# Will this change to a Trainium2 kernel pass its check?

The kernel runs 3 model parts in a row (falcon3, mt5d, qwen306) on the 8 cores of one Trainium2 chip. It is written with Tile and Bass and kept as a source tree under src/, which a build step joins into one file. The check builds it, runs it in the instruction-level simulator with the race detector on, and compares the outputs with a reference. The source before the change passes.

## The change

~~~diff
--- a/src/common/consts.py
+++ b/src/common/consts.py
@@ -52,7 +52,7 @@
         self.rows_in = b.close()
     def load_core(self, k):
         b = k.batch[2]
-        b.load(self.core, self.core[:], self.table[ds(k.pool.partition_id(), 1), :, :].rearrange("c p n -> (c p) n"))
+        b.load(self.core, self.core[:], self.table[ds(k.rank, 1), :, :].rearrange("c p n -> (c p) n"))
         self.core_in = b.close()
     def make(self, k):
         line, g, v = k.G, k.pool, k.dve
--- a/src/common/exchange.py
+++ b/src/common/exchange.py
@@ -13,14 +13,19 @@
         self.block = k.tc.collective(replica_groups=[list(range(8))], sems=sems, shared_outs=shared)
         self.cc = self.block.__enter__()
         self.free = list(self.cc.sems)
-    def send(self, dst, src, block, **pattern):
+    def send(self, dst, src, late, **pattern):
         sem = self.free.pop(0)
-        inc = self.cc.remote_dma_broadcast_einops(dst, src, remote_sem=sem, **pattern)
+        arrival = sem, self.cc.remote_dma_broadcast_einops(dst, src, remote_sem=sem, **pattern), dst
+        if late:
+            return arrival
+        self.arrive(arrival)
+    def arrive(self, arrival, block=False):
+        sem, inc, dst = arrival
         self.cc.wait_inc(sem, inc, acquire=[dst], block_collective=block)
-    def gather(self, dst, src, pattern, block=False):
-        self.send(dst, src, block, repeat=pattern)
-    def scatter(self, dst, src, pattern, block=False):
-        self.send(dst, src, block, rearrange=pattern)
+    def gather(self, dst, src, pattern, late=False):
+        return self.send(dst, src, late, repeat=pattern)
+    def scatter(self, dst, src, pattern):
+        self.send(dst, src, False, rearrange=pattern)
     def to_first(self, dst, slot, src):
         sem = self.free.pop(0)
         for arm in self.tc.SwitchCoreId([mybir.EngineType.Pool], n=ARMS):
--- a/src/falcon3/ffn.py
+++ b/src/falcon3/ffn.py
@@ -13,14 +13,14 @@
         k.P.wait(*rows)
         rows.append(norms.across(k, p.rbc[:, 128 * t:128 * t + 128], p.small[:, 12 + t:13 + t], p.diag2, k.bank[7], t, p.factors_in))
     return rows
-def gate_up(k, m, group, which=(0, 1)):
+def gate_up(k, m, t, group, which=(0, 1)):
     p = k.f
     for i in which:
         w = (p.gate, p.up)[i][group]
-        out = k.bank[m][:, 256 * i:256 * i + 256].rearrange("p (t n) -> p t n", n=128)
+        out = k.bank[m][:, 256 * i + 128 * t:256 * i + 128 * t + 128]
         for j in range(4 * group, 4 * group + 4):
-            x = p.x1_all[:, :, j // 2, 128 * (j % 2):128 * (j % 2) + 128]
-            mm = k.pe.matmul(out, w[:, j % 4, 128 * m:128 * m + 128], x, start=i == 0 and j == 0, stop=j == 15, skip_group_check=True)
+            mm = k.pe.matmul(out, w[:, j % 4, 128 * m:128 * m + 128], p.x1_all[t][:, j // 2, 128 * (j % 2):128 * (j % 2) + 128],
+                             start=i == 0 and j == 0 and t == 0, stop=j == 15, skip_group_check=True)
     return mm
 def unit(k, m, full):
     p = k.f
@@ -36,25 +36,32 @@
     p = k.f
     k.V.wait(act_in)
     return k.V.up(k.dve.tensor_tensor(p.hid[:, m, :], p.act[m % 2][:], p.glu[m % 2][:, 1, :], ALU.mult))
-def run(k, behind):
+def start(k, t):
+    p = k.f
+    k.P.wait(*p.ffn_in[0])
+    for m in range(7):
+        mm = gate_up(k, m, t, 0)
+    k.P.up(mm)
+def finish(k, behind):
     p, acts = k.f, []
     p.hid_in, p.bank_free = [], {}
-    for group in range(2):
-        for i in range(2):
-            k.P.wait(p.ffn_in[group][i])
-            for m in range(7):
-                gate_up(k, m, group, (i,))
-        if group == 0:
-            factor_columns(k)
+    factor_columns(k)
+    for i in range(2):
+        k.P.wait(p.ffn_in[1][i])
+        for m in range(7):
+            for t in range(2):
+                gate_up(k, m, t, 1, (i,))
     p.rows = factor_rows(k)
     behind()
     k.P.wait(*p.rows)
     for group in range(2):
-        gate_up(k, 7, group)
+        for t in range(2):
+            gate_up(k, 7, t, group)
     for group in (2, 3):
         k.P.wait(*p.ffn_in[group])
         for m in range(8):
-            mm = gate_up(k, m, group)
+            gate_up(k, m, 0, group)
+            mm = gate_up(k, m, 1, group)
             if group == 3:
                 acts.append(unit(k, m, k.P.up(mm)))
                 if m:
--- a/src/falcon3/front.py
+++ b/src/falcon3/front.py
@@ -1,6 +1,6 @@
 from src.common import norms
 from src.common.arena import BF16
-from src.common.kernel import ACT, ALU, ds
+from src.common.kernel import ACT, ALU
 from src.common.warm import warm
 from src.falcon3.config import DIM
 def transpose_x(k):
@@ -28,9 +28,10 @@
 def own_x(k):
     p = k.f
     b = k.bank[3].bitcast(BF16)
+    k.P.wait(k.c.core_in)
     for m in range(2):
         for t in range(2):
-            full = k.pe.transpose(b[:, 256 * m + 128 * t:256 * m + 128 * t + 128], p.x_rows[:, t, ds(k.rank * 256 + m, 128, 2)], k.c.ident[:])
+            full = k.pe.transpose(b[:, 256 * m + 128 * t:256 * m + 128 * t + 128], p.x_own[:, t, m::2], k.c.ident[:])
     k.A.wait(k.P.up(full))
     p.own_done = k.A.up(k.act.copy(p.x_ownT[:], b[:, 0:512].rearrange("p (m n) -> p m n", m=2)))
 def token_factors(k):
--- a/src/falcon3/load.py
+++ b/src/falcon3/load.py
@@ -1,7 +1,11 @@
+from src.common.kernel import ds
 def x(k):
     p = k.f
     src = k.ins["falcon3_x"].rearrange("(t p) d -> p t d", p=128)
     p.x_in = [k.w.load(p.x_rows, p.x_rows[:, t, :], src[:, t, :]) for t in range(2)]
+def own_x(k):
+    src = k.ins["falcon3_x"].rearrange("(t p) d -> p t d", p=128)
+    k.batch[2].load(k.f.x_own, k.f.x_own[:], src[:, :, ds(k.rank * 256, 256)])
 def paired(k, tensor, name, lo, hi):
     src = k.ins[name].rearrange("(c p m) n -> p c (m n)", p=128, m=2)
     dst = tensor.rearrange("p (c m) n -> p c (m n)", m=2)
--- a/src/falcon3/plan.py
+++ b/src/falcon3/plan.py
@@ -15,7 +15,7 @@
         self.down = a.region("C").take("f_down", [128, 8, 2048], BF16, (F_FRONT, M_QKV))
         E = a.region("E")
         self.mix_all = [E.take(f"f_mix_all{t}", [128, 8, 256], BF16, (F_ATT, F_WO2)) for t in range(2)]
-        self.x1_all = E.take("f_x1_all", [128, 2, 8, 256], BF16, (F_WO, F_FFN2))
+        self.x1_all = [E.take(f"f_x1_all{t}", [128, 8, 256], BF16, (F_WO, F_FFN2)) for t in range(2)]
         self.x1_own = E.take("f_x1_own", [128, 8, 64], BF16, (F_WO2, M_SELF))
         self.ssq_all = E.take("f_ssq_all", [8, 256], F32, (F_WO, F_FFN))
         E = a.region("E", 0)
@@ -45,6 +45,7 @@
         T = a.region("S", 17, 4)
         self.p = [T.take(f"f_p{t}", [128, 256], BF16, (F_ATT, F_ATT)) for t in range(2)]
         self.pT = [T.take(f"f_pT{t}", [128, 2, 128], BF16, (F_ATT, F_ATT)) for t in range(2)]
+        self.x_own = a.region("S", 19).take("f_x_own", [128, 2, 256], BF16, EARLY)
         self.hid = a.region("S", 0).take("f_hid", [128, 8, 256], BF16, (F_FFN, M_QKV))
         self.act = [a.region("S", 4 + 3 * t).take(f"f_act{t}", [128, 256], F32, (F_FFN, F_FFN2)) for t in range(2)]
         self.glu = [a.region("S", 16 + 2 * t).take(f"f_glu{t}", [128, 2, 256], F32, (F_FFN, F_FFN2)) for t in range(2)]
--- a/src/falcon3/wo.py
+++ b/src/falcon3/wo.py
@@ -36,7 +36,7 @@
             last = k.pool.tensor_copy(dst[:, m, s:s + n // w, at:at + w], src)
     k.G.up(last)
 def send(k, t):
-    k.x.gather(k.f.x1_all[:, t], k.f.x1g[t][:], "R p f -> S p R f")
+    k.x.gather(k.f.x1_all[t][:], k.f.x1g[t][:], "R p f -> S p R f")
 def send_squares(k):
     k.x.gather(k.f.ssq_all[:], k.f.ssq[:], "R p f -> S (R p) f")
 def send_residual(k):
--- a/src/mt5d/load.py
+++ b/src/mt5d/load.py
@@ -13,14 +13,15 @@
     p.w_in["mem"] = [k.w.load(p.mem, p.mem[:, 0, :], ins["mt5d_mem"][0:128, :]),
                      k.w.load(p.mem, p.mem[0:32, 1, :], ins["mt5d_mem"][128:160, :])]
     paired(k, "wck", "w_ck")
+def values(k):
     paired(k, "wcv", "w_cv")
 def first(k, names):
     for n in names:
         paired(k, "w" + n, "w_" + n, 3)
 def second(k):
     plain(k, "wo", "w_o", 3)
+    paired(k, "wcq", "w_cq", 3)
 def third(k):
-    paired(k, "wcq", "w_cq", 3)
     plain(k, "wco", "w_co", 3)
     paired(k, "gate", "w_gate")
     paired(k, "up", "w_up")
--- a/src/mt5d/memory.py
+++ b/src/mt5d/memory.py
@@ -10,7 +10,7 @@
             full = k.pe.transpose(b[:, n * j:n * j + n], p.mem[0:n, t, pairs(j)], c.ident[0:n, 0:n])
         line.wait(k.P.up(full))
         p.memT_in.append(line.up(copy(p.memT[:, :, 128 * t:128 * t + n], b[:, 0:6 * n].rearrange("p (j n) -> p j n", j=6))))
-def project(k):
+def project_keys(k):
     p = k.m
     k.P.wait(*p.memT_in, *p.w_in["wck"])
     b = k.bank[6]
@@ -20,6 +20,8 @@
                              start=m == 0 and j == 0, stop=j == 5, skip_group_check=True)
     k.V.wait(k.P.up(mm))
     k.V.up(k.dve.tensor_copy(p.ck[:], b[:, 0:480].rearrange("p (m n) -> p m n", m=3)))
+def project_values(k):
+    p = k.m
     k.P.wait(*p.w_in["wcv"])
     for t, n, dst, bank in ((0, 128, p.cv, 7), (1, 32, p.cv2, 5)):
         b = k.bank[bank]
@@ -27,9 +29,11 @@
             mm = k.pe.matmul(b[0:n, 0:384], p.memT[:, j, 128 * t:128 * t + n], p.wcv[:, j, :], start=j == 0, stop=j == 5)
         k.A.wait(k.P.up(mm))
         k.A.up(k.act.copy(dst[:], b[0:n, 0:384]))
-def send(k):
+def send_keys(k):
     p = k.m
     k.x.gather(p.ck_all[:], p.ck[:].rearrange("p m n -> p (m n)"), "R p f -> S p R f")
+def send_values(k):
+    p = k.m
     k.x.gather(p.cv_all[:], p.cv[:], "R p f -> S p R f")
     for u in range(2):
         k.x.gather(p.cv_tail[u][:], p.cv2[16 * u:16 * u + 16, :], "R p f -> S (R p) f")
--- a/src/mt5d/plan.py
+++ b/src/mt5d/plan.py
@@ -4,19 +4,18 @@
     def __init__(self, a):
         self.w_in = {}
         D = a.region("D")
-        early = (F_FRONT, F_ATT)
-        self.mem = D.take("m_mem", [128, 2, 768], BF16, early)
-        self.memT = D.take("m_memT", [128, 6, 160], BF16, early)
-        self.wck = D.take("m_wck", [128, 6, 384], BF16, early)
-        self.wcv = D.take("m_wcv", [128, 6, 384], BF16, early)
+        self.mem = D.take("m_mem", [128, 2, 768], BF16, (F_FRONT, F_ATT))
+        self.wck = D.take("m_wck", [128, 6, 384], BF16, (F_FRONT, F_ATT))
+        self.memT = D.take("m_memT", [128, 6, 160], BF16, (F_FRONT, M_QKV))
+        self.wcv = D.take("m_wcv", [128, 6, 384], BF16, (F_FFN, M_QKV))
         X = a.region("X")
-        self.ck = X.take("m_ck", [128, 3, 160], BF16, (F_ATT, F_FFN2))
-        self.cv = X.take("m_cv", [128, 384], BF16, (F_ATT, F_FFN2))
-        self.cv2 = X.take("m_cv2", [32, 384], BF16, (F_ATT, F_FFN2))
-        D = a.region("D")
-        self.ck_all = D.take("m_ck_all", [128, 8, 480], BF16, (F_FFN, M_CROSS))
-        self.cv_all = D.take("m_cv_all", [128, 8, 384], BF16, (F_FFN, M_CROSS))
-        self.cv_tail = [D.take(f"m_cv_tail{u}", [128, 384], BF16, (F_FFN, M_CROSS)) for u in range(2)]
+        self.ck = X.take("m_ck", [128, 3, 160], BF16, (F_ATT, M_SELF))
+        self.cv = X.take("m_cv", [128, 384], BF16, (M_QKV, M_SELF))
+        self.cv2 = X.take("m_cv2", [32, 384], BF16, (M_QKV, M_SELF))
+        self.ck_all = a.region("D").take("m_ck_all", [128, 8, 480], BF16, (M_QKV, M_CROSS))
+        C = a.region("C")
+        self.cv_all = C.take("m_cv_all", [128, 8, 384], BF16, (M_SELF, M_CROSS))
+        self.cv_tail = [C.take(f"m_cv_tail{u}", [128, 384], BF16, (M_SELF, M_CROSS)) for u in range(2)]
         A = a.region("A")
         for n, last in (("wq", M_QKV), ("wk", M_QKV), ("wv", M_QKV), ("wo", M_MID), ("wcq", M_MID)):
             setattr(self, n, A.take("m_" + n, [128, 6, 768], BF16, (F_FFN, last)))
--- a/src/mt5d/qkv.py
+++ b/src/mt5d/qkv.py
@@ -1,5 +1,6 @@
 from src.common.kernel import ACT, ALU
 from src.common.products import columns, plain
+from src.mt5d import memory
 def begin(k, y0):
     p = k.m
     src = k.f.y0T[:, 0:6, :]
@@ -34,8 +35,9 @@
 def send(k):
     p = k.m
     k.x.gather(p.k_all[:], p.k[:].rearrange("p i n -> p (i n)"), "R p f -> S p R f")
-    for u in range(2):
-        k.x.gather(p.v_all[u][:], p.v[12 * u:12 * u + 12, :], "R p f -> S (R p) f")
+    last = [k.x.gather(p.v_all[u][:], p.v[12 * u:12 * u + 12, :], "R p f -> S (R p) f", late=u == 1) for u in range(2)][1]
+    memory.send_keys(k)
+    k.x.arrive(last, block=True)
 def query(k, name, bank, factor=None, sums=None):
     p = k.m
     w = getattr(p, name)
--- a/src/qwen306/plan.py
+++ b/src/qwen306/plan.py
@@ -7,9 +7,8 @@
         self.v_past = B.take("q_v_past", [128, 16, 4, 128], BF16, (F_FFN2 + 1, Q_ATT))
         self.k_rows = B.take("q_k_rows", [128, 16, 4, 128], BF16, (F_FFN2 + 1, Q_QKV))
         self.kT = a.region("C", 16).take("q_kT", [128, 16, 512], BF16, (M_SELF, Q_ATT))
-        C = a.region("C")
-        self.gate = C.take("q_gate", [128, 8, 384], BF16, (M_SELF, Q_FFN))
-        self.up = C.take("q_up", [128, 8, 384], BF16, (M_SELF, Q_FFN))
+        self.gate = a.region("C", 8).take("q_gate", [128, 8, 384], BF16, (M_SELF, Q_FFN))
+        self.up = a.region("D", 7.5).take("q_up", [128, 8, 384], BF16, (M_SELF, Q_FFN))
         self.sum1 = a.region("X").take("q_sum1", [128, 8, 128], BF16, (M_CO, Q_OUT))
         self.sum2 = a.region("B0", 29.5).take("q_sum2", [128, 8, 128], BF16, (M_CO, Q_OUT))
         A = a.region("A")
--- a/src/schedule.py
+++ b/src/schedule.py
@@ -14,16 +14,19 @@
     p = k.f
     with Section(k):
         tables(k, LN_EXP)
-        k.rank = k.pe.partition_id()
         load.x(k)
         k.c.make(k)
         load.gain(k)
         load.turn_rows(k)
         k.c.load(k)
+        k.rank = k.pool.partition_id()
+        load.own_x(k)
         k.c.load_core(k)
         load.qkv(k)
+        k.w.depth = 6
         m_load.memory(k)
         load.wo(k)
+        load.gate_up(k, 0, "gate")
         k.c.make_rest(k)
         front.run(k, attention.start)
         front.own_x(k)
@@ -35,12 +38,13 @@
     attention.send(k, 1)
     with Section(k):
         memory.turn(k)
-        memory.project(k)
+        memory.project_keys(k)
+        warm(k, 4, 6)
     for t in range(2):
         with Section(k):
             if t == 0:
                 k.w.hold_sent(p.mix[1])
-                load.gate_up(k, 0, "gate")
+                load.gate_up(k, 0, "up")
             wo.run(k, t)
         wo.send(k, t)
     with Section(k):
@@ -51,12 +55,17 @@
     wo.send_residual(k)
     with Section(k):
         k.w.hold_sent(p.x1g[1])
-        load.gate_up(k, 0, "up")
-        for group in (1, 2, 3):
+        k.w.depth = 4
+        m_load.values(k)
+        load.gate_up(k, 1)
+        ffn.start(k, 0)
+    with Section(k):
+        ffn.start(k, 1)
+        for group in (2, 3):
             load.gate_up(k, group)
         load.down(k)
-        m_load.first(k, "k")
-        ffn.run(k, lambda: tables(k, SILU))
+        m_load.first(k, "kv")
+        ffn.finish(k, lambda: tables(k, SILU))
         down.first(k)
         down.product(k, (4, 5))
     down.send(k, 0)
@@ -64,7 +73,7 @@
     p = k.m
     with Section(k):
         k.w.hold_sent(k.f.part[0])
-        m_load.first(k, "vq")
+        m_load.first(k, "q")
         m_load.second(k)
         down.product(k, range(6, 13))
     with Section(k):
@@ -77,13 +86,14 @@
     with Section(k):
         qkv.keys_values(k, factor)
     qkv.send(k)
-    memory.send(k)
     with Section(k):
-        k.w.hold_sent(p.k)
+        memory.project_values(k)
+        qkv.query(k, "wq", 4, factor)
+        warm(k, 4, 6)
+    memory.send_values(k)
+    with Section(k):
+        k.w.hold_sent(p.ck)
         m_load.third(k)
-        qkv.query(k, "wq", 4, factor)
-        warm(k, 7, 6)
-    with Section(k):
         q_load.keys(k, 0, 8)
         q_load.front(k)
         m_attention.first(k)
@@ -110,7 +120,6 @@
         reduce.add_up(k, 1, 4, k.A)
         k.turner.run(k, 7, (5, 6, 7))
     with Section(k):
-        q_load.rest(k)
         m_ffn.run(k)
     m_ffn.send(k)
 def qwen306(k):
@@ -125,6 +134,8 @@
         reduce.rows(k, (4, 6))
     reduce.send(k)
     with Section(k):
+        k.w.hold_sent(k.m.part)
+        q_load.rest(k)
         q_qkv.take_x(k, 4)
         warm(k, 7, 4)
         q_qkv.turn(k, *q_qkv.project(k, 5))
@@ -166,7 +177,7 @@
     m.norm = Columns(k, m_config.TILES, m_config.COLS, m_config.DIM, m.sq, m.hg, m.r)
     q.norm = Columns(k, q_config.TILES, q_config.SEQ, q_config.DIM, q.sq, q.hg, q.r)
     k.turner = cache.Turner(k)
-    into = (*f.mix_all, f.x1_all, f.ssq_all, f.x1_own, *f.part_in, m.k_all, *m.v_all, m.ck_all, m.cv_all, *m.cv_tail, m.h_all, m.part_in, m.next_in, q.sum1, q.sum2)
+    into = (*f.mix_all, *f.x1_all, f.ssq_all, f.x1_own, *f.part_in, m.k_all, *m.v_all, m.ck_all, m.cv_all, *m.cv_tail, m.h_all, m.part_in, m.next_in, q.sum1, q.sum2)
     k.x = Exchange(k, 23, [t[:] for t in into] + [t[:, :] for t in (k.y0_all, k.y1_all)])
     with tc.manual_schedule():
         falcon3(k)
~~~

## Review

The change moves loads, sends, tiles and the rank register across many files, and src/schedule.py holds the order of all stages. Which sections, sends and loads stand in which order before the change, in lines 1 to 80?

~~~text
$ cat -n src/schedule.py | sed -n '1,80p'
1	from src.common.consts import Consts
2	from src.common.exchange import Exchange
3	from src.common.kernel import Kernel
4	from src.common.lines import Section
5	from src.common.norms import Columns
6	from src.common.warm import warm
7	from src.falcon3 import attention, down, ffn, front, load, plan, reduce, wo
8	from src.mt5d import attention as m_attention, config as m_config, cross, ffn as m_ffn, load as m_load, memory, out, plan as m_plan, qkv, reduce as m_reduce
9	from src.qwen306 import attention as q_attention, cache, config as q_config, ffn as q_ffn, load as q_load, plan as q_plan, qkv as q_qkv
10	LN_EXP, SILU, GELU = "natural_log_exp_and_others", "silu_and_others", "gelu_apprx_tanh_and_others"
11	def tables(k, name):
12	    k.act.preload_act_table_set(name)
13	def falcon3(k):
14	    p = k.f
15	    with Section(k):
16	        tables(k, LN_EXP)
17	        k.rank = k.pe.partition_id()
18	        load.x(k)
19	        k.c.make(k)
20	        load.gain(k)
21	        load.turn_rows(k)
22	        k.c.load(k)
23	        k.c.load_core(k)
24	        load.qkv(k)
25	        m_load.memory(k)
26	        load.wo(k)
27	        k.c.make_rest(k)
28	        front.run(k, attention.start)
29	        front.own_x(k)
30	        warm(k, 7, 2)
31	        attention.first(k)
32	    attention.send(k, 0)
33	    with Section(k):
34	        attention.second(k)
35	    attention.send(k, 1)
36	    with Section(k):
37	        memory.turn(k)
38	        memory.project(k)
39	    for t in range(2):
40	        with Section(k):
41	            if t == 0:
42	                k.w.hold_sent(p.mix[1])
43	                load.gate_up(k, 0, "gate")
44	            wo.run(k, t)
45	        wo.send(k, t)
46	    with Section(k):
47	        wo.squares(k)
48	        wo.residual(k)
49	        warm(k, 4, 20)
50	    wo.send_squares(k)
51	    wo.send_residual(k)
52	    with Section(k):
53	        k.w.hold_sent(p.x1g[1])
54	        load.gate_up(k, 0, "up")
55	        for group in (1, 2, 3):
56	            load.gate_up(k, group)
57	        load.down(k)
58	        m_load.first(k, "k")
59	        ffn.run(k, lambda: tables(k, SILU))
60	        down.first(k)
61	        down.product(k, (4, 5))
62	    down.send(k, 0)
63	def mt5d(k):
64	    p = k.m
65	    with Section(k):
66	        k.w.hold_sent(k.f.part[0])
67	        m_load.first(k, "vq")
68	        m_load.second(k)
69	        down.product(k, range(6, 13))
70	    with Section(k):
71	        tables(k, LN_EXP)
72	        qkv.begin(k, reduce.add_up(k, 0, 4, k.V))
73	        qkv.mask(k)
74	        down.product(k, (13,))
75	        factor = p.norm.factors(k.bank[5], p.small[0:32, 15:16])
76	        down.product(k, (14, 15))
77	    with Section(k):
78	        qkv.keys_values(k, factor)
79	    qkv.send(k)
80	    memory.send(k)
~~~

Lines 1 to 80 of src/schedule.py gave the stages to memory.send. Which sections and sends follow from line 80 on?

~~~text
$ cat -n src/schedule.py | sed -n '80,159p'
80	    memory.send(k)
81	    with Section(k):
82	        k.w.hold_sent(p.k)
83	        m_load.third(k)
84	        qkv.query(k, "wq", 4, factor)
85	        warm(k, 7, 6)
86	    with Section(k):
87	        q_load.keys(k, 0, 8)
88	        q_load.front(k)
89	        m_attention.first(k)
90	    with Section(k):
91	        m_attention.second(k)
92	        out.add_to_x(k, "wo", 7)
93	        p.norm.begin(p.x[:], "mt5d_g_c", p.x_in, p.h)
94	        warm(k, 2, 3)
95	        qkv.query(k, "wcq", 1, sums=0)
96	        k.G.wait(p.q_in)
97	    down.send(k, 1)
98	    with Section(k):
99	        cross.first(k)
100	    with Section(k):
101	        cross.second(k)
102	        out.add_to_x(k, "wco", 4)
103	        p.norm.begin(p.x[:], "mt5d_g_m", p.x_in)
104	        p.norm.scaled(k.bank[2], p.hn[:], (3, 3))
105	    k.x.gather(p.h_all[:], p.hn[:].rearrange("p i n -> p (i n)"), "R p f -> S p R f")
106	    with Section(k):
107	        tables(k, GELU)
108	        k.w.hold_sent(p.hn)
109	        q_load.values(k, 0, 8)
110	        reduce.add_up(k, 1, 4, k.A)
111	        k.turner.run(k, 7, (5, 6, 7))
112	    with Section(k):
113	        q_load.rest(k)
114	        m_ffn.run(k)
115	    m_ffn.send(k)
116	def qwen306(k):
117	    p = k.q
118	    with Section(k):
119	        tables(k, LN_EXP)
120	        k.pool.memset(p.qrow[:], 0.0)
121	        k.pool.memset(p.sum2[:], 0.0)
122	        p.zeroed = k.G.up(k.pool.memset(p.qpad[:], 0.0))
123	        warm(k, 5, 2)
124	        k.turner.run(k, 9, (0, 1, 2, 3, 7))
125	        reduce.rows(k, (4, 6))
126	    reduce.send(k)
127	    with Section(k):
128	        q_qkv.take_x(k, 4)
129	        warm(k, 7, 4)
130	        q_qkv.turn(k, *q_qkv.project(k, 5))
131	        warm(k, 7, 5)
132	        full, s2 = q_attention.scores(k)
133	        done = q_attention.rows(k, full, s2)
134	        warm(k, 5, 7)
135	        q_attention.mixed(k, done)
136	        q_ffn.parts(k, p.wo, p.mix, 2, 2, p.part[0], p.mix_in, p.w_in["wo"])
137	    q_ffn.send(k, p.sum1, p.part[0])
138	    k.is_first = k.sp.partition_id() == 0
139	    reduce.store(k)
140	    with Section(k):
141	        m_reduce.run(k, (3, 4))
142	        warm(k, 7, 4)
143	    m_reduce.send(k)
144	    with Section(k):
145	        p.x_in = q_ffn.total(k, p.sum1, 5, p.x)
146	        p.norm.begin(p.x[:], "qwen306_g_m", p.x_in, p.h)
147	        warm(k, 7, 3)
148	        factor = p.norm.factors(k.bank[6])
149	        tables(k, SILU)
150	    with Section(k):
151	        hid = q_ffn.hidden(k, factor, 0)
152	    with Section(k):
153	        q_ffn.parts(k, p.down, p.hid, 3, 2, p.part[1], hid, p.w_in["down"])
154	        warm(k, 7, 8)
155	    k.x.to_first(p.sum2[:], lambda r: p.sum2[:, r, :], p.part[1][:])
156	    with Section(k):
157	        y2 = q_ffn.total(k, p.sum2, 3, p.y2T)
158	        q_ffn.rows(k, y2, (5, 6))
159	    m_reduce.store(k)
~~~

The schedule uses Section from src/common/lines.py around most stages, and the lines read so far do not show what a Section orders. What do Section, wait and up in src/common/lines.py do?

~~~text
$ cat -n src/common/lines.py | sed -n '1,74p'
1	class Counter:
2	    def __init__(self, k, name):
3	        self.k, self.sem, self.n, self.base, self.clocks = k, k.tc.alloc_semaphore(name), 0, 0, {}
4	        k.counters.append(self)
5	    def up(self, ins, by=1, line=None):
6	        ins.then_inc(self.sem, by)
7	        self.n += by
8	        self.clocks[self.n] = dict(line.seen)
9	        return self, self.n
10	def implies(mark, other):
11	    (who, n), (c, m) = mark, other
12	    return n >= m if who is c else who.clocks[n].get(c, 0) >= m
13	class Line(Counter):
14	    def __init__(self, k, eng, name):
15	        super().__init__(k, name)
16	        self.eng, self.seen, self.name, self.open = eng, {}, name, set()
17	    def up(self, ins):
18	        mark = super().up(ins, 1, self)
19	        for touched in self.open:
20	            self.k.section.touch(mark, *touched)
21	        self.open = set()
22	        return mark
23	    def wait(self, *marks):
24	        for m in marks:
25	            if m is None:
26	                continue
27	            who, n = m
28	            if n > who.base and n > self.seen.get(who, 0):
29	                self.eng.wait_ge(who.sem, n - who.base)
30	                for c, v in (*who.clocks[n].items(), (who, n)):
31	                    self.seen[c] = max(v, self.seen.get(c, 0))
32	class Engine:
33	    def __init__(self, line):
34	        self.line = line
35	    def __getattr__(self, name):
36	        method, line = getattr(self.line.eng, name), self.line
37	        def call(*args, **kw):
38	            named = (("out" if i == 0 else "", a) for i, a in enumerate(args))
39	            for key, a in (*named, *kw.items()):
40	                if hasattr(a, "tensor"):
41	                    line.open.add((a.tensor.name, key in ("out", "accum_out")))
42	            return method(*args, **kw)
43	        return call
44	class Section:
45	    def __init__(self, k):
46	        self.k, self.done, self.last = k, {}, {}
47	    def __enter__(self):
48	        for c in self.k.counters:
49	            c.base = c.n
50	        self.body = self.k.tc.tile_critical(done=self.done)
51	        self.body.__enter__()
52	        self.k.section = self
53	        return self
54	    def touch(self, mark, name, writes):
55	        who, n = mark
56	        self.last.setdefault((name, writes), {})[who] = n
57	    def marks(self, name):
58	        found = dict(self.last.get((name, True), {}))
59	        if not (found and name in self.k.arena.constants):
60	            for who, n in self.last.get((name, False), {}).items():
61	                found[who] = max(n, found.get(who, 0))
62	        found = list(found.items())
63	        return [m for m in found if not any(implies(o, m) for o in found if o is not m)]
64	    def __exit__(self, *exc):
65	        if exc[0] is None:
66	            for c in self.k.counters:
67	                if c.n > c.base:
68	                    self.done[c.sem, c.n - c.base] = []
69	                assert not getattr(c, "open", None), f"{c.name}: no mark behind the uses of {c.open}"
70	            for name in dict.fromkeys(name for name, _ in self.last):
71	                for who, n in self.marks(name):
72	                    self.done.setdefault((who.sem, n - who.base), []).append(self.k.arena.tensors[name][:])
73	        self.k.section = None
74	        return self.body.__exit__(*exc)
~~~

Section clears nothing itself, and Line.wait skips marks of earlier sections, since it needs n above base; the order between sections likely rests on tile_critical and the done marks. Hazards so far: gate loaded early, x_own bytes in region S, peers writing cv_all over f_down. Which spans and offsets do the tiles of src/falcon3/plan.py have?

~~~text
$ cat -n src/falcon3/plan.py | sed -n '1,53p'
1	from src.common.arena import BF16, F32
2	from src.common.stages import F_ATT, F_DOWN, F_FFN, F_FFN2, F_FRONT, F_WO, F_WO2, M_QKV, M_SELF
3	EARLY = (F_FRONT, F_FRONT)
4	class Plan:
5	    def __init__(self, a):
6	        self.tile_in = {}
7	        self.ffn_in = {}
8	        A = a.region("A")
9	        self.x_rows = A.take("f_x_rows", [128, 2, 2048], BF16, EARLY)
10	        self.xT = A.take("f_xT", [128, 16, 256], BF16, EARLY)
11	        self.wq, self.wk, self.wv = (A.take(f"f_w{n}", [128, 16, 256], BF16, EARLY) for n in "qkv")
12	        self.wo = A.take("f_wo", [128, 16, 256], BF16, (F_FRONT, F_WO2))
13	        B = a.region("B0"), a.region("B1")
14	        self.gate, self.up = ([r.take(f"f_{n}{g}", [128, 4, 1024], BF16, (F_FRONT, F_FFN)) for g in range(4)] for r, n in zip(B, ("gate", "up")))
15	        self.down = a.region("C").take("f_down", [128, 8, 2048], BF16, (F_FRONT, M_QKV))
16	        E = a.region("E")
17	        self.mix_all = [E.take(f"f_mix_all{t}", [128, 8, 256], BF16, (F_ATT, F_WO2)) for t in range(2)]
18	        self.x1_all = E.take("f_x1_all", [128, 2, 8, 256], BF16, (F_WO, F_FFN2))
19	        self.x1_own = E.take("f_x1_own", [128, 8, 64], BF16, (F_WO2, M_SELF))
20	        self.ssq_all = E.take("f_ssq_all", [8, 256], F32, (F_WO, F_FFN))
21	        E = a.region("E", 0)
22	        self.part_in = [E.take(f"f_part_in{i}", [128, 8, n], BF16, (F_DOWN, M_SELF)) for i, n in enumerate((192, 320))]
23	        E = a.region("E", 8)
24	        self.part = [E.take(f"f_part{i}", [128, 8, n], BF16, (F_DOWN, M_SELF)) for i, n in enumerate((192, 320))]
25	        self.junk = a.region("E", 8).take("f_junk", [128, 2048], BF16, EARLY)
26	        S = a.region("S", 0, 8)
27	        self.q, self.k, self.v = (S.take(f"f_{n}", [128, 2, 256], BF16, (F_FRONT, F_ATT)) for n in "qkv")
28	        self.mix = [S.take(f"f_mix{t}", [128, 256], BF16, (F_ATT, F_WO2)) for t in range(2)]
29	        self.x_ownT = S.take("f_x_ownT", [128, 2, 256], BF16, (F_FRONT, F_WO2))
30	        self.rbc = S.take("f_rbc", [128, 256], F32, (F_FRONT, F_FFN2))
31	        self.small = S.take("f_small", [128, 16], F32, (F_FRONT, F_FFN))
32	        F = a.region("S", 8, 9)
33	        self.t1, self.t2 = (F.take(f"f_t{i}", [128, 2, 256], F32, EARLY) for i in (1, 2))
34	        self.cos, self.sin = (F.take(f"f_{n}", [128, 256], F32, EARLY) for n in ("cos", "sin"))
35	        self.cos_rows, self.sin_rows = (F.take(f"f_{n}_rows", [128, 2, 128], BF16, EARLY) for n in ("cos", "sin"))
36	        self.diag = F.take("f_diag", [128, 2, 128], F32, EARLY)
37	        self.gain, self.gain_raw = F.take("f_gain", [128, 16], F32, EARLY), F.take("f_gain_raw", [128, 16], BF16, EARLY)
38	        W = a.region("S", 8, 8)
39	        self.x1f = [W.take(f"f_x1f{t}", [128, 2, 128], F32, (F_WO, F_FFN)) for t in range(2)]
40	        self.x1g = [W.take(f"f_x1g{t}", [128, 256], BF16, (F_WO, F_FFN)) for t in range(2)]
41	        self.sq = [W.take(f"f_sq{t}", [128, 256], BF16, (F_WO, F_WO2)) for t in range(2)]
42	        self.x1b = W.take("f_x1b", [128, 8, 64], BF16, (F_WO, F_FFN))
43	        self.ssq = W.take("f_ssq", [1, 256], F32, (F_WO, F_FFN))
44	        self.diag2 = W.take("f_diag2", [128, 2, 128], F32, (F_WO, F_FFN))
45	        T = a.region("S", 17, 4)
46	        self.p = [T.take(f"f_p{t}", [128, 256], BF16, (F_ATT, F_ATT)) for t in range(2)]
47	        self.pT = [T.take(f"f_pT{t}", [128, 2, 128], BF16, (F_ATT, F_ATT)) for t in range(2)]
48	        self.hid = a.region("S", 0).take("f_hid", [128, 8, 256], BF16, (F_FFN, M_QKV))
49	        self.act = [a.region("S", 4 + 3 * t).take(f"f_act{t}", [128, 256], F32, (F_FFN, F_FFN2)) for t in range(2)]
50	        self.glu = [a.region("S", 16 + 2 * t).take(f"f_glu{t}", [128, 2, 256], F32, (F_FFN, F_FFN2)) for t in range(2)]
51	        Y = a.region("S", 8, 5)
52	        self.y0T = Y.take("f_y0T", [128, 16, 32], BF16, (F_DOWN, M_SELF))
53	        self.y0r = Y.take("f_y0r", [32, 2048], BF16, (F_DOWN, M_SELF))
~~~

In src/falcon3/plan.py the gate tiles fill B0 from F_FRONT on, and region S holds f_t1 to f_gain_raw from 8 and f_p, f_pT from 17, so x_own at 19 is apart. Batch 2 carries both x_own and the core table, and own_x waits the mark of the second, so an older mark of batch 2 would be open to the new increment. Which loads use which batch, and where do they close, in src/common/consts.py?

~~~text
$ cat -n src/common/consts.py | sed -n '24,91p'
24	        self.turn = take("turn", [128, 128], F32)
25	        self.pair = take("pair", [128, 16], F32)
26	        self.zero = take("zero", [128, 512], BF16)
27	        self.core = take("core", [128, 2], F32)
28	        self.key_at = take("key_at", [128, 192], F32)
29	        self.eps = take("eps", [128, 1], F32)
30	        self.rows = take("rows", [R + 2, 256], BF16)
31	        self.cols = take("cols", [128, 4, R + 2], F32)
32	        self.table = k.nc.inline_tensor(per_core_table(), "t_core")
33	        k.arena.constants |= {t.name for t in vars(self).values() if hasattr(t, "name")}
34	        self.at, at = {}, 0
35	        for name, n in ROWS:
36	            self.at[name] = (at, at + n)
37	            at += n
38	    def col(self, name):
39	        lo, hi = self.at[name]
40	        return self.cols[:, 0:2, lo:hi].rearrange("p m r -> p r m")
41	    def head(self, i, j):
42	        return self.cols[:, 2 + j, R + i:R + i + 1]
43	    def load(self, k):
44	        b, ins = k.batch[1], k.ins
45	        for name, n in ROWS:
46	            lo, hi = self.at[name]
47	            b.load(self.rows, self.rows[lo:hi, :], ins[name].rearrange("(r n) -> r n", r=n))
48	        for j, (gain, part) in enumerate((("qwen306_g_qn", "qwen306_cos"), ("qwen306_g_kn", "qwen306_sin"))):
49	            b.load(self.rows, self.rows[R:R + 1, 128 * j:128 * j + 128], ins[gain].rearrange("(r n) -> r n", r=1))
50	            for h in (0, 64):
51	                b.load(self.rows, self.rows[R + 1:R + 2, 128 * j + h:128 * j + h + 64], ins[part][:, :])
52	        self.rows_in = b.close()
53	    def load_core(self, k):
54	        b = k.batch[2]
55	        b.load(self.core, self.core[:], self.table[ds(k.pool.partition_id(), 1), :, :].rearrange("c p n -> (c p) n"))
56	        self.core_in = b.close()
57	    def make(self, k):
58	        line, g, v = k.G, k.pool, k.dve
59	        gap = line.up(g.iota(self.gap[:], [[1, 128]], base=0, channel_multiplier=-1, allow_small_or_imprecise_dtypes=True))
60	        k.V.wait(gap)
61	        v.tensor_scalar(self.ident[:], self.gap[:], 0.0, None, ALU.is_equal)
62	        self.ident_in = k.V.up(v.tensor_scalar(self.ident_f[:], self.gap[:], 0.0, None, ALU.is_equal))
63	        self.zero_in = line.up(g.memset(self.zero[:], 0.0))
64	        g.memset(self.ones_f[:], 1.0)
65	        g.memset(self.ones[:], 1.0)
66	        self.ones_in = line.up(g.memset(self.eps[:], EPS))
67	        self.iotas = line.up(g.iota(self.key_at[:], [[1, 192]], base=0, channel_multiplier=0, allow_small_or_imprecise_dtypes=True))
68	        for q in range(4):
69	            rows = self.pair[32 * q:32 * q + 32, :]
70	            k.G.wait(self.iotas)
71	            self.iotas = line.up(g.iota(rows, [[-2, 16]], base=8 * q, channel_multiplier=1, allow_small_or_imprecise_dtypes=True))
72	    def turn_cols(self, k, bank, free):
73	        k.P.wait(self.rows_in, self.ident_in, free)
74	        b, n = bank.bitcast(BF16), R + 2
75	        views = (self.rows[:, 0::2], self.rows[:, 1::2], self.rows[:, 0:128], self.rows[:, 128:256])
76	        for i, view in enumerate(views):
77	            full = k.pe.transpose(b[:, n * i:n * i + n], view, self.ident[0:n, 0:n])
78	        k.V.wait(k.P.up(full))
79	        self.cols_in = k.V.up(k.dve.tensor_copy(self.cols[:], b[:, 0:4 * n].rearrange("p (i n) -> p i n", i=4)))
80	    def make_rest(self, k):
81	        v = k.dve
82	        k.V.wait(self.iotas)
83	        v.tensor_scalar(self.causal[:], self.gap[:], 0.0, NEG, ALU.is_gt, ALU.mult)
84	        minus = k.V.up(v.tensor_scalar(self.turn[:], self.gap[:], -64.0, -1.0, ALU.is_equal, ALU.mult))
85	        k.V.wait(minus)
86	        v.scalar_tensor_tensor(self.turn[:], self.gap[:], 64.0, self.turn[:], ALU.is_equal, ALU.add)
87	        square = k.V.up(v.tensor_scalar(self.pair[:], self.pair[:], -0.5, None, ALU.add))
88	        k.V.wait(square)
89	        square = k.V.up(v.tensor_tensor(self.pair[:], self.pair[:], self.pair[:], ALU.mult))
90	        k.V.wait(square)
91	        self.rest_in = k.V.up(v.tensor_scalar(self.pair[:], self.pair[:], 0.3, NEG, ALU.is_gt, ALU.mult))
~~~

Batch and core_in uses outside src/common/consts.py were not all seen, and other users of the batches decide the count in core_in. Which lines in src use batch[, close(), core_in or the Pool queue for loads?

~~~text
$ grep -rnE 'batch\[|\.close\(|w\.hold|core_in|c\.core\b|self\.core\b|w\.depth|\.load\(|memory\.|gpsimd|partition_id' src
src/schedule.py:17:        k.rank = k.pe.partition_id()
src/schedule.py:22:        k.c.load(k)
src/schedule.py:37:        memory.turn(k)
src/schedule.py:38:        memory.project(k)
src/schedule.py:42:                k.w.hold_sent(p.mix[1])
src/schedule.py:53:        k.w.hold_sent(p.x1g[1])
src/schedule.py:66:        k.w.hold_sent(k.f.part[0])
src/schedule.py:80:    memory.send(k)
src/schedule.py:82:        k.w.hold_sent(p.k)
src/schedule.py:108:        k.w.hold_sent(p.hn)
src/schedule.py:138:    k.is_first = k.sp.partition_id() == 0
src/schedule.py:175:    k.x.close()
src/qwen306/load.py:4:    k.q.w_in[name] = [k.w.load(dst, dst[:].rearrange("p (c m) n -> p c (m n)", m=2), src)]
src/qwen306/load.py:7:    k.q.w_in[name] = [k.w.load(dst, dst[:], k.ins["qwen306_" + source].rearrange("(k p) n -> p k n", p=128))]
src/qwen306/load.py:12:        mark = k.w.load(dst, dst[:, 2 * h:2 * h + 2].rearrange("p b t d -> p b (t d)"), src[:, 2 * h:2 * h + 2, :])
src/common/consts.py:27:        self.core = take("core", [128, 2], F32)
src/common/consts.py:44:        b, ins = k.batch[1], k.ins
src/common/consts.py:47:            b.load(self.rows, self.rows[lo:hi, :], ins[name].rearrange("(r n) -> r n", r=n))
src/common/consts.py:49:            b.load(self.rows, self.rows[R:R + 1, 128 * j:128 * j + 128], ins[gain].rearrange("(r n) -> r n", r=1))
src/common/consts.py:51:                b.load(self.rows, self.rows[R + 1:R + 2, 128 * j + h:128 * j + h + 64], ins[part][:, :])
src/common/consts.py:52:        self.rows_in = b.close()
src/common/consts.py:54:        b = k.batch[2]
src/common/consts.py:55:        b.load(self.core, self.core[:], self.table[ds(k.pool.partition_id(), 1), :, :].rearrange("c p n -> (c p) n"))
src/common/consts.py:56:        self.core_in = b.close()
src/common/kernel.py:16:            (nc.tensor, "pe"), (nc.scalar, "act"), (nc.vector, "dve"), (nc.gpsimd, "pool"), (nc.sync, "sp")))
src/mt5d/cross.py:16:            mm = k.pe.matmul(out, p.q[half, h // 2, :], memory.keys(k, h, 128 * u, 128 * u + n), start=True, stop=True)
src/mt5d/cross.py:55:        for n, (values, keys, t) in enumerate(memory.values(k, h)):
src/mt5d/ffn.py:31:        nxt = k.V.up(k.dve.scalar_tensor_tensor(p.next[:, 2 * u:2 * u + 2, :], x, k.c.core[:, 1:2], wide, ALU.mult, ALU.add))
src/mt5d/load.py:5:    k.m.w_in[name] = [k.w.load(dst, dst[:, n * i:n * i + n], src[:, n * i:n * i + n]) for i in range(pieces)]
src/mt5d/load.py:10:    k.m.w_in[name] = [k.w.load(dst, rows[:, n * i:n * i + n], src[:, n * i:n * i + n]) for i in range(pieces)]
src/mt5d/load.py:13:    p.w_in["mem"] = [k.w.load(p.mem, p.mem[:, 0, :], ins["mt5d_mem"][0:128, :]),
src/mt5d/load.py:14:                     k.w.load(p.mem, p.mem[0:32, 1, :], ins["mt5d_mem"][128:160, :])]
src/mt5d/qkv.py:11:    k.dve.tensor_scalar(k.m.mask[:], c.key_at[:], c.core[:, 0:1], -1.0e30, ALU.is_gt, ALU.mult)
src/falcon3/load.py:4:    p.x_in = [k.w.load(p.x_rows, p.x_rows[:, t, :], src[:, t, :]) for t in range(2)]
src/falcon3/load.py:17:                p.w_in[n].append(k.w.load(w, w[:, 8 * h:8 * h + 8, :], src[:, 8 * h:8 * h + 8, :]))
src/falcon3/load.py:19:    p, b = k.f, k.batch[0]
src/falcon3/load.py:20:    b.load(p.gain_raw, p.gain_raw[:], k.ins["falcon3_g_a"].rearrange("(p kt) -> p kt", p=128))
src/falcon3/load.py:21:    k.V.wait(b.close())
src/falcon3/load.py:24:    p, b = k.f, k.batch[1]
src/falcon3/load.py:26:        b.load(dst, dst[:], k.ins[name].rearrange("(p t) d -> p t d", t=2))
(43 lines in all)
~~~

Batch 2 is used by load_core alone, with rows_in on batch 1, so core_in counts both loads that the changed source puts on it. The send of the memory's keys now runs inside qkv.send, between keys_values and query, and that of its values follows query; the peers' use of wck and f_down should be over by then. What does src/mt5d/qkv.py wait for and write before the sends of p.k and p.v?

~~~text
$ cat -n src/mt5d/qkv.py | sed -n '1,45p'
1	from src.common.kernel import ACT, ALU
2	from src.common.products import columns, plain
3	def begin(k, y0):
4	    p = k.m
5	    src = k.f.y0T[:, 0:6, :]
6	    p.norm.begin(src, "mt5d_g_a", y0, p.h)
7	    k.G.wait(y0)
8	    p.x_in = k.G.up(k.pool.tensor_copy(p.x[:], src))
9	def mask(k):
10	    c = k.c
11	    k.dve.tensor_scalar(k.m.mask[:], c.key_at[:], c.core[:, 0:1], -1.0e30, ALU.is_gt, ALU.mult)
12	def factored(k, out, bank, full, factor):
13	    n = out.shape[2]
14	    k.V.wait(full, factor)
15	    b = k.bank[bank][:, 0:192].rearrange("p (i n) -> p i n", i=6)[:, :, 0:n]
16	    return k.V.up(k.dve.tensor_tensor(out, b, k.m.r[:, 0:n].unsqueeze(1).to_broadcast([128, 6, n]), ALU.mult))
17	def keys_values(k, factor):
18	    p = k.m
19	    k.P.wait(p.norm.ready, *p.w_in["wk"])
20	    keys = factored(k, p.k[:], 6, columns(k, k.bank[6], p.wk, p.h, 6, 6, 32, plain), factor)
21	    col = p.small[0:32, 15:16]
22	    for bank, lo, hi in ((7, 0, 512), (5, 512, 768)):
23	        b = k.bank[bank]
24	        k.P.wait(*p.w_in["wv"])
25	        for j in range(6):
26	            mm = k.pe.matmul(b[0:32, 0:hi - lo], p.h[:, j, :], p.wv[:, j, lo:hi], start=j == 0, stop=j == 5)
27	        full = k.P.up(mm)
28	        if bank == 7:
29	            k.V.wait(full, factor)
30	            k.V.up(k.dve.tensor_scalar(p.v[:, lo:hi], b[0:32, 0:hi - lo], col, None, ALU.mult))
31	        else:
32	            k.A.wait(full, factor)
33	            k.A.up(k.act.activation(p.v[:, lo:hi], b[0:32, 0:hi - lo], ACT.Copy, scale=col))
34	def send(k):
35	    p = k.m
36	    k.x.gather(p.k_all[:], p.k[:].rearrange("p i n -> p (i n)"), "R p f -> S p R f")
37	    for u in range(2):
38	        k.x.gather(p.v_all[u][:], p.v[12 * u:12 * u + 12, :], "R p f -> S (R p) f")
39	def query(k, name, bank, factor=None, sums=None):
40	    p = k.m
41	    w = getattr(p, name)
42	    if sums is not None:
43	        factor = p.norm.factors(k.bank[sums])
44	    k.P.wait(p.norm.ready, *p.w_in[name])
45	    p.q_in = factored(k, p.q[:], bank, columns(k, k.bank[bank], w, p.h, 6, 6, 32, plain), factor)
~~~

In src/mt5d/qkv.py query ends with a DVE read of its bank, and the change puts warm(k, 4, 6) behind query(k, "wq", 4). What does warm write, and after which wait?

~~~text
$ grep -rnE . src/common/warm.py
1:def warm(k, bank, count):
2:    k.P.wait(k.c.zero_in)
3:    for _ in range(count):
4:        mm = k.pe.matmul(k.bank[bank][:], k.c.zero[:, 0:128], k.c.zero[:], start=True, stop=True)
5:    return k.P.up(mm)
~~~

src/common/warm.py waits for zero_in alone and then writes a whole bank, so warm(k, 4, 6) behind query with bank 4 looks unordered with the DVE read in factored. Does columns in src/common/products.py hold any PE wait on the reader or another bank?

~~~text
$ grep -rnE . src/common/products.py
1:from src.common.tokens import pairs
2:def plain(i):
3:    return slice(128 * i, 128 * i + 128)
4:def columns(k, bank, w, src, tiles, depth, tokens, how=pairs, at=0):
5:    for i in range(tiles):
6:        for j in range(depth):
7:            mm = k.pe.matmul(bank[:, at + tokens * i:at + tokens * i + tokens], w[:, j, how(i)], src[:, j, :],
8:                             start=at == 0 and i == 0 and j == 0, stop=j == depth - 1, skip_group_check=True)
9:    return k.P.up(mm)
10:def added(k, bank, parts, width, last=None):
11:    for s in range(8):
12:        mm = k.pe.matmul(bank[:, 0:width], k.c.ident[:], parts(s), start=s == 0, stop=s == 7 and last is None)
13:    if last is not None:
14:        mm = k.pe.matmul(bank[:, 0:width], k.c.ident[:], last, start=False, stop=True)
15:    return k.P.up(mm)
~~~

The schedule lines decide the order query then warm, and the old line 85 warmed bank 7. Because ffn.start leaves open sums in banks 0 to 6, each bank owner in the changed sections matters. The part of src/falcon3/ffn.py printed in the change left open what factor_columns and unit wait for before they use bank 7 and the other banks. Does the new order of start and finish lose a wait there, in lines 1 to 62?

~~~text
$ cat -n src/falcon3/ffn.py | sed -n '1,62p'
1	from src.common import norms
2	from src.common.kernel import ACT, ALU
3	from src.falcon3.config import DIM
4	def factor_columns(k):
5	    p = k.f
6	    b = k.bank[7]
7	    for t in range(2):
8	        mm = k.pe.matmul(b[:, 256 + t:257 + t], p.ssq_all[:, 128 * t:128 * t + 128], k.c.ones_f[0:8, 0:1], start=True, stop=True)
9	    p.factors_in = norms.rsqrt(k, p.small[:, 12:14], b[:, 256:258], DIM, k.P.up(mm))
10	def factor_rows(k):
11	    p, rows = k.f, []
12	    for t in range(2):
13	        k.P.wait(*rows)
14	        rows.append(norms.across(k, p.rbc[:, 128 * t:128 * t + 128], p.small[:, 12 + t:13 + t], p.diag2, k.bank[7], t, p.factors_in))
15	    return rows
16	def gate_up(k, m, group, which=(0, 1)):
17	    p = k.f
18	    for i in which:
19	        w = (p.gate, p.up)[i][group]
20	        out = k.bank[m][:, 256 * i:256 * i + 256].rearrange("p (t n) -> p t n", n=128)
21	        for j in range(4 * group, 4 * group + 4):
22	            x = p.x1_all[:, :, j // 2, 128 * (j % 2):128 * (j % 2) + 128]
23	            mm = k.pe.matmul(out, w[:, j % 4, 128 * m:128 * m + 128], x, start=i == 0 and j == 0, stop=j == 15, skip_group_check=True)
24	    return mm
25	def unit(k, m, full):
26	    p = k.f
27	    g, act = p.glu[m % 2], p.act[m % 2]
28	    last = p.hid_in[m - 2] if m >= 2 else None
29	    k.V.wait(full, *p.rows, last)
30	    scaled = k.V.up(k.dve.tensor_tensor(g[:], k.bank[m][:].rearrange("p (i n) -> p i n", i=2),
31	                                        p.rbc[:].unsqueeze(1).to_broadcast([128, 2, 256]), ALU.mult))
32	    k.A.wait(scaled, last)
33	    p.bank_free[m] = scaled
34	    return k.A.up(k.act.activation(act[:], g[:, 0, :], ACT.Silu))
35	def close(k, m, act_in):
36	    p = k.f
37	    k.V.wait(act_in)
38	    return k.V.up(k.dve.tensor_tensor(p.hid[:, m, :], p.act[m % 2][:], p.glu[m % 2][:, 1, :], ALU.mult))
39	def run(k, behind):
40	    p, acts = k.f, []
41	    p.hid_in, p.bank_free = [], {}
42	    for group in range(2):
43	        for i in range(2):
44	            k.P.wait(p.ffn_in[group][i])
45	            for m in range(7):
46	                gate_up(k, m, group, (i,))
47	        if group == 0:
48	            factor_columns(k)
49	    p.rows = factor_rows(k)
50	    behind()
51	    k.P.wait(*p.rows)
52	    for group in range(2):
53	        gate_up(k, 7, group)
54	    for group in (2, 3):
55	        k.P.wait(*p.ffn_in[group])
56	        for m in range(8):
57	            mm = gate_up(k, m, group)
58	            if group == 3:
59	                acts.append(unit(k, m, k.P.up(mm)))
60	                if m:
61	                    p.hid_in.append(close(k, m - 1, acts[m - 1]))
62	    p.hid_in.append(close(k, 7, acts[7]))
~~~

src/falcon3/ffn.py keeps the waits on bank 7 and rows. Does the check report warm(k, 4, 6) against the DVE read of bank 4?

## Verdict

1. The change loads gate, wcv and x_own at new times, splits the memory sends, moves cv_all, q_gate and q_up, and starts the FFN per half.
2. x_own lies at S 19 to 20 KiB, beside f_p and f_pT (17 to 19). core_in closes behind both loads of batch 2, which src uses nowhere else before the change (grep), so that count is closed.
3. f_gate has B0 from F_FRONT in falcon3/plan.py. The one start flag per bank stays on the first matmul, t == 0. The wait of ffn.start on earlier marks is skipped by Line.wait; ordering by Section.done is likely but not read in the library.
4. cv_all overwrites f_down on peers; keys_values follows down.product (14, 15) on PE. ck_all over wck goes behind the k send, likely safe.
5. Heaviest: query(k, "wq", 4, factor) makes PE write bank 4, and factored (qkv.py 12 to 16) reads it on DVE. Before, warm(k, 7, 6) followed, on another bank. Now warm(k, 4, 6) follows. warm.py waits for zero_in alone, then writes all of bank 4; columns adds no wait. No PE wait on q_in stands between, so PE overwrites bank 4 while DVE may read it. The race detector should report this pair: data race.

Forecast: data race.

## The check

~~~text
tile_stack_falcon3_mt5d_qwen306.py: 41 modules, 1717 lines
E   concourse.bass_interp.WorkerRaceCondition: Worker process crashed during simulation: 1 (exit code 1), 3 (exit code 1), 4 (exit code 1), 5 (exit code 1), 6 (exit code 1), 7 (exit code 1), 8 (exit code 1)
E   Worker 1 raised bass_rust.PsumBankConflict: PSUM bank conflict (core 0): DVE READ(bank4) and the earlier PE WRITE(bank4) both use PSUM bank 4, partitions 0-31, and nothing orders them: the earlier instruction is PE instruction #1050 and engine DVE is only synchronized with PE instructions through #1049. Two engines may not access one 2048-byte PSUM bank within the same 32-partition quadrant at the same time, reads included and whether or not their bytes overlap (here partitions 0-127 on PE and 0-127 on DVE): the bank is one single-ported RAM per partition and the hardware does not arbitrate. On trn2 the NEFF runs to completion and NRT reports TRAINIUM_NC_ERROR_TYPE_PSUM_COLLISION (NRT_EXEC_COMPLETED_WITH_ERR, code 1004), a colliding read can return corrupted data and a colliding Activation or DVE write is mostly dropped; measured for every pairing of a PE write, an Activation read or write and a DVE read or write in one block, clean across quadrants and across banks. Order the two with a semaphore wait, or put them on different banks. (neuron-cc's scheduler fences such pairs, in 
E   Prior Instruction I-1951 :  PE Matmult out=[dt.float32@bank4_set:[[512, 128], [1, 512]]] in=[dt.bfloat16@timed_kernel/c_zero_102_set:[[512, 128], [1, 512]], dt.bfloat16@timed_kernel/c_zero_102_set:[[512, 128], [1, 128]]] start_tensor_calc=True stop_tensor_calc=True tile_size=(128, 128) tile_position=(0, 0)  layer=timed_kernel
E   Current Instruction I-1950 : DVE TensorTensor wait:S[dve]>=64 out=[dt.bfloat16@timed_kernel/m_q_203_set:[[192, 128], [1, 192]]] in=[dt.float32@bank4_set:[[512, 128], [1, 192]], dt.float32@timed_kernel/m_r_202_set:[[32, 128], [0, 6], [1, 32]]] op=AluOpType.mult  update:S[dve]++1 layer=timed_kernel
E   Prior WRITE AP: PhysicalAccessPattern(ap=[[512, 128], [1, 512]], offset=0, dtype=dt.float32, dynamic_ap_info=None, memref='bank4', memsetref='bank4_set', shape_register=None, bass_ap=None)
E   Current READ AP: PhysicalAccessPattern(ap=[[512, 128], [1, 192]], offset=0, dtype=dt.float32, dynamic_ap_info=None, memref='bank4', memsetref='bank4_set', shape_register=None, bass_ap=None)
E   Prior Instruction Traceback:
E     File "test_sim_stack_falcon3_mt5d_qwen306.py", line 1161, in test_tile_stack_falcon3_mt5d_qwen306
E       _rtest()
E     File "test_sim_stack_falcon3_mt5d_qwen306.py", line 867, in test_tile_stack_falcon3_mt5d_qwen306
E       _ret = tile_stack_falcon3_mt5d_qwen306_kernel(tc, ins, outs)
E     File "src/main.py:6, in tile_stack_falcon3_mt5d_qwen306_kernel
E       schedule__run(tc, ins, outs)
E     File "src/schedule.py:184, in schedule__run
E       schedule__mt5d(k)
E     File "src/schedule.py:92, in schedule__mt5d
E       common_warm__warm(k, 4, 6)
E     File "src/common/warm.py:4, in common_warm__warm
E       mm = k.pe.matmul(k.bank[bank][:], k.c.zero[:, 0:128], k.c.zero[:], start=True, stop=True)
E     File "src/common/lines.py:42, in call
E       return method(*args, **kw)
E   Current Instruction Traceback:
E     File "test_sim_stack_falcon3_mt5d_qwen306.py", line 1161, in test_tile_stack_falcon3_mt5d_qwen306
E       _rtest()
E     File "test_sim_stack_falcon3_mt5d_qwen306.py", line 867, in test_tile_stack_falcon3_mt5d_qwen306
E       _ret = tile_stack_falcon3_mt5d_qwen306_kernel(tc, ins, outs)
E     File "src/main.py:6, in tile_stack_falcon3_mt5d_qwen306_kernel
E       schedule__run(tc, ins, outs)
E     File "src/schedule.py:184, in schedule__run
E       schedule__mt5d(k)
E     File "src/schedule.py:91, in schedule__mt5d
E       mt5d_qkv__query(k, "wq", 4, factor)
E     File "src/mt5d/qkv.py:47, in mt5d_qkv__query
E       p.q_in = mt5d_qkv__factored(k, p.q[:], bank, common_products__columns(k, k.bank[bank], w, p.h, 6, 6, 32, common_products__plain), factor)
E     File "src/mt5d/qkv.py:17, in mt5d_qkv__factored
E       return k.V.up(k.dve.tensor_tensor(out, b, k.m.r[:, 0:n].unsqueeze(1).to_broadcast([128, 6, n]), common_kernel__ALU.mult))
E     File "src/common/lines.py:42, in call
E       return method(*args, **kw)
E   (The other workers' errors are in this exception's `raised`, and on stderr.)
1 failed
~~~

## Finding the cause

The check names bank 4, with PE's warm from src/schedule.py line 92 against DVE's read from query on line 91. Does check.log show other workers raising the same conflict, or a different one?

~~~text
$ grep -rnE 'Worker [0-9]+ raised|PsumBankConflict|RaceCondition' check.log
436:E   concourse.bass_interp.WorkerRaceCondition: Worker process crashed during simulation: 1 (exit code 1), 3 (exit code 1), 4 (exit code 1), 5 (exit code 1), 6 (exit code 1), 7 (exit code 1), 8 (exit code 1)
437:E   Worker 1 raised bass_rust.PsumBankConflict: PSUM bank conflict (core 0): DVE READ(bank4) and the earlier PE WRITE(bank4) both use PSUM bank 4, partitions 0-31, and nothing orders them: the earlier instruction is PE instruction #1050 and engine DVE is only synchronized with PE instructions through #1049. Two eng
~~~

Line 91 and line 92 of src/schedule.py bring about the conflict on bank 4. Which other stages stand in the same section and in the one behind it?

~~~text
$ cat -n src/schedule.py | sed -n '72,104p'
72	def mt5d(k):
73	    p = k.m
74	    with Section(k):
75	        k.w.hold_sent(k.f.part[0])
76	        m_load.first(k, "q")
77	        m_load.second(k)
78	        down.product(k, range(6, 13))
79	    with Section(k):
80	        tables(k, LN_EXP)
81	        qkv.begin(k, reduce.add_up(k, 0, 4, k.V))
82	        qkv.mask(k)
83	        down.product(k, (13,))
84	        factor = p.norm.factors(k.bank[5], p.small[0:32, 15:16])
85	        down.product(k, (14, 15))
86	    with Section(k):
87	        qkv.keys_values(k, factor)
88	    qkv.send(k)
89	    with Section(k):
90	        memory.project_values(k)
91	        qkv.query(k, "wq", 4, factor)
92	        warm(k, 4, 6)
93	    memory.send_values(k)
94	    with Section(k):
95	        k.w.hold_sent(p.ck)
96	        m_load.third(k)
97	        q_load.keys(k, 0, 8)
98	        q_load.front(k)
99	        m_attention.first(k)
100	    with Section(k):
101	        m_attention.second(k)
102	        out.add_to_x(k, "wo", 7)
103	        p.norm.begin(p.x[:], "mt5d_g_c", p.x_in, p.h)
104	        warm(k, 2, 3)
~~~

The section with line 92 is known from src/schedule.py. Which banks do project_keys and project_values in src/mt5d/memory.py use, and who reads them?

~~~text
$ cat -n src/mt5d/memory.py | sed -n '1,40p'
1	from src.common.arena import BF16
2	from src.common.tokens import pairs
3	def turn(k):
4	    p, c = k.m, k.c
5	    p.memT_in = []
6	    k.P.wait(*p.w_in["mem"])
7	    for t, n, bank, line, copy in ((0, 128, 7, k.V, k.dve.tensor_copy), (1, 32, 6, k.A, k.act.copy)):
8	        b = k.bank[bank].bitcast(BF16)
9	        for j in range(6):
10	            full = k.pe.transpose(b[:, n * j:n * j + n], p.mem[0:n, t, pairs(j)], c.ident[0:n, 0:n])
11	        line.wait(k.P.up(full))
12	        p.memT_in.append(line.up(copy(p.memT[:, :, 128 * t:128 * t + n], b[:, 0:6 * n].rearrange("p (j n) -> p j n", j=6))))
13	def project_keys(k):
14	    p = k.m
15	    k.P.wait(*p.memT_in, *p.w_in["wck"])
16	    b = k.bank[6]
17	    for m in range(3):
18	        for j in range(6):
19	            mm = k.pe.matmul(b[:, 160 * m:160 * m + 160], p.wck[:, j, 128 * m:128 * m + 128], p.memT[:, j, :],
20	                             start=m == 0 and j == 0, stop=j == 5, skip_group_check=True)
21	    k.V.wait(k.P.up(mm))
22	    k.V.up(k.dve.tensor_copy(p.ck[:], b[:, 0:480].rearrange("p (m n) -> p m n", m=3)))
23	def project_values(k):
24	    p = k.m
25	    k.P.wait(*p.w_in["wcv"])
26	    for t, n, dst, bank in ((0, 128, p.cv, 7), (1, 32, p.cv2, 5)):
27	        b = k.bank[bank]
28	        for j in range(6):
29	            mm = k.pe.matmul(b[0:n, 0:384], p.memT[:, j, 128 * t:128 * t + n], p.wcv[:, j, :], start=j == 0, stop=j == 5)
30	        k.A.wait(k.P.up(mm))
31	        k.A.up(k.act.copy(dst[:], b[0:n, 0:384]))
32	def send_keys(k):
33	    p = k.m
34	    k.x.gather(p.ck_all[:], p.ck[:].rearrange("p m n -> p (m n)"), "R p f -> S p R f")
35	def send_values(k):
36	    p = k.m
37	    k.x.gather(p.cv_all[:], p.cv[:], "R p f -> S p R f")
38	    for u in range(2):
39	        k.x.gather(p.cv_tail[u][:], p.cv2[16 * u:16 * u + 16, :], "R p f -> S (R p) f")
40	def keys(k, h, lo, hi):
~~~

Behind the section stands m_attention.first, which follows the warm-up on PE. Which banks do the mt5d sources name, so that a bank outside those of query and project_values can be picked?

~~~text
$ grep -rnE bank src/mt5d
src/mt5d/reduce.py:4:def run(k, banks):
src/mt5d/reduce.py:6:    b = k.bank[banks[0]]
src/mt5d/reduce.py:9:    b = k.bank[banks[1]].bitcast(BF16)
src/mt5d/cross.py:9:    b = (k.bank[2 * g], k.bank[2 * g + 1])
src/mt5d/cross.py:20:    b = (k.bank[2 * g], k.bank[2 * g + 1])
src/mt5d/cross.py:30:    b = k.bank[6 + g % 2].bitcast(BF16)
src/mt5d/memory.py:7:    for t, n, bank, line, copy in ((0, 128, 7, k.V, k.dve.tensor_copy), (1, 32, 6, k.A, k.act.copy)):
src/mt5d/memory.py:8:        b = k.bank[bank].bitcast(BF16)
src/mt5d/memory.py:16:    b = k.bank[6]
src/mt5d/memory.py:26:    for t, n, dst, bank in ((0, 128, p.cv, 7), (1, 32, p.cv2, 5)):
src/mt5d/memory.py:27:        b = k.bank[bank]
src/mt5d/attention.py:9:    b = k.bank[g]
src/mt5d/attention.py:19:    rows = k.bank[g][:, 0:192]
src/mt5d/attention.py:27:    b = k.bank[3 + g].bitcast(BF16)
src/mt5d/ffn.py:5:    b = (k.bank[2 * m], k.bank[2 * m + 1])
src/mt5d/ffn.py:20:        b = k.bank[4 + u]
src/mt5d/qkv.py:13:def factored(k, out, bank, full, factor):
src/mt5d/qkv.py:16:    b = k.bank[bank][:, 0:192].rearrange("p (i n) -> p i n", i=6)[:, :, 0:n]
src/mt5d/qkv.py:21:    keys = factored(k, p.k[:], 6, columns(k, k.bank[6], p.wk, p.h, 6, 6, 32, plain), factor)
src/mt5d/qkv.py:23:    for bank, lo, hi in ((7, 0, 512), (5, 512, 768)):
src/mt5d/qkv.py:24:        b = k.bank[bank]
src/mt5d/qkv.py:29:        if bank == 7:
src/mt5d/qkv.py:41:def query(k, name, bank, factor=None, sums=None):
src/mt5d/qkv.py:45:        factor = p.norm.factors(k.bank[sums])
src/mt5d/qkv.py:47:    p.q_in = factored(k, p.q[:], bank, columns(k, k.bank[bank], w, p.h, 6, 6, 32, plain), factor)
src/mt5d/out.py:3:def mix(k, banks, product):
src/mt5d/out.py:6:    for half, (bank, line, copy) in enumerate(zip(banks, (k.A, k.V), (k.act.copy, k.dve.tensor_copy))):
src/mt5d/out.py:7:        b = k.bank[bank]
src/mt5d/out.py:14:def add_to_x(k, name, bank):
src/mt5d/out.py:16:    w, b = getattr(p, name), k.bank[bank]
~~~

The log prints the bank 4 conflict for worker 1 alone, and the grep showed no other kind. In the section with line 92, project_values names banks 7 and 5 and query gets 4, while bank 6 stands in an earlier section, in keys_values. Does the check pass once the warm-up writes bank 6?

The message names DVE READ(bank4) and an earlier PE WRITE(bank4) that nothing orders. In src/schedule.py line 91, qkv.query(k, "wq", 4, factor) lets PE fill bank 4 and mark it, and factored in src/mt5d/qkv.py then reads it on DVE into m_q. Line 92, warm(k, 4, 6), put in by the change in place of warm(k, 7, 6), makes PE write the whole of bank 4 right behind. The warm in src/common/warm.py waits for zero_in alone, never for DVE. DVE is known to follow PE instruction 1049, and the warm-up matmul is 1050. Bank 7 would not do either, since project_values now has ACT read banks 7 and 5 in this section. Bank 6 is not named by the section's stages.

~~~diff
--- a/src/schedule.py
+++ b/src/schedule.py
@@ -89,7 +89,7 @@
     with Section(k):
         memory.project_values(k)
         qkv.query(k, "wq", 4, factor)
-        warm(k, 4, 6)
+        warm(k, 6, 6)
     memory.send_values(k)
     with Section(k):
         k.w.hold_sent(p.ck)
~~~

The bank 4 conflict should be gone, since the section's stages leave bank 6 alone. The earlier DVE read of bank 6 in keys_values is likely ordered by the section's done marks. The check likely passes, though later stages of the changed kernel have not yet been run.

~~~text
tile_stack_falcon3_mt5d_qwen306.py: 41 modules, 1717 lines
Relative error of output 0 in the simulator: 4.502e-03
Relative error of output 1 in the simulator: 7.207e-03
Relative error of output 2 in the simulator: 7.350e-03
1 passed
~~~

## Why

In src/schedule.py the change put warm(k, 4, 6) directly behind qkv.query(k, "wq", 4, factor). In query, PE fills bank 4, and factored in src/mt5d/qkv.py has DVE read it into m_q. Before PE writes the whole bank, src/common/warm.py asks for zero_in and for no mark of DVE, so nothing there holds PE until that read is done. The check raised PsumBankConflict on bank 4 between that read and the warm-up's write, the pair that the verdict had named. Moving this warm-up to bank 6, and changing nothing else, let the check pass, which isolates the shared bank. In these runs the warm-up directly behind the wq query failed on the query's own bank 4 and held on a bank that its section's other stages did not use: 7 in the source before the change, 6 in the version that passed.

Read before the verdict: src/schedule.py:1-80, src/schedule.py:80-159, src/common/lines.py:1-74, src/falcon3/plan.py:1-53, src/common/consts.py:24-91, src/mt5d/qkv.py:1-45, src/falcon3/ffn.py:1-62.
